# Will this change to a Trainium2 kernel pass its check?

The kernel runs 3 model parts in a row (beit, qwen317, starcoder3) on the 8 cores of one Trainium2 chip. It is written with Tile and Bass and kept as a source tree under src/, which a build step joins into one file. The check builds it, runs it in the instruction-level simulator with the race detector on, and compares the outputs with a reference. The source before the change passes.

## The change

~~~diff
--- a/src/beit/attention.py
+++ b/src/beit/attention.py
@@ -3,9 +3,8 @@
 from src.common.arena import narrow, narrow16, wide
 from src.common.evac import by_act, by_dve
 from src.common.matmul import flip
-from src.common.softmax import peak, weigh
+from src.common.softmax import divide, peak
 from src.common.stream import landed
-from src.common.warm import warm
 def ready(k, turned):
     nc, s = k.nc, k.s
     for n in turned[:-1]:
@@ -24,21 +23,26 @@
     peak(k, u, wide(k, w)[:, :640], (s.pw, 2 * w + 2), (s.fw[w % 2], 2), probs(k, u))
 def probs(k, u):
     return k.t.bp[:, u // 2 % 2, u % 2, :]
-def turn(k, n, u, e):
-    k.nc.tensor.wait_ge(k.s.sp, u + 1)
+def turn(k, n, u, w, e):
+    k.nc.tensor.wait_ge(k.s.fw[w % 2], 2 * (w // 2) + 2)
     flip(k, n, probs(k, u), range(5))
     (by_act if e else by_dve)(k, k.t.bpts[:, e, :], narrow16(k, n)[:, :640], (k.s.pn, n + 1), k.s.fn[n % 4])
-def mix(k, n, n0):
+def mix(k, n, n0, u):
     nc, s, t = k.nc, k.s, k.t
     nc.tensor.wait_ge(s.fn[n % 4], n // 4)
     bank = narrow(k, n)[:, :128]
     for e in range(2):
-        rows = slice(64 * e, 64 * e + 64)
-        nc.tensor.wait_ge(s.fn[(n0 + e) % 4], (n0 + e) // 4 + 1)
+        nc.tensor.wait_ge(s.fn[n0[e] % 4], n0[e] // 4 + 1)
         for r in range(5):
-            last = nc.tensor.matmul(bank[rows, :], t.bqkv[:, r, 256 + 64 * e:320 + 64 * e], t.bpts[:, e, r * 128:r * 128 + 128], start=r == 0, stop=r == 4)
+            last = nc.tensor.matmul(bank[:, 64 * e:64 * e + 64], t.bpts[:, e, r * 128:r * 128 + 128], t.bqkv[:, r, 256 + 64 * e:320 + 64 * e], start=r == 0, stop=r == 4)
     last.then_inc(s.pn, 1)
-    by_act(k, t.bmix[:], bank, (s.pn, n + 1), s.fn[n % 4])
+    halves = lambda x: x.rearrange("q (e d) -> q e d", e=2)
+    divide(k, u, u // 2, halves(bank), halves(t.bmixq[:]), (s.pn, n + 1), s.fn[n % 4])
+def turn_mixed(k, n, mixed):
+    nc, s, t = k.nc, k.s, k.t
+    nc.tensor.wait_ge(s.fn[mixed % 4], mixed // 4 + 1)
+    flip(k, n, t.bmixq[:], range(1))
+    by_act(k, t.bmix[:], narrow16(k, n)[:, :128], (s.pn, n + 1), s.fn[n % 4])
 def project(k, n, m, mixed):
     nc, s, t = k.nc, k.s, k.t
     for i in range(2):
@@ -46,42 +50,41 @@
         nc.tensor.wait_ge(s.fn[q % 4], q // 4)
         nc.tensor.wait_ge(s.fn[mixed % 4], mixed // 4 + 1)
         nc.tensor.matmul(narrow(k, q), t.bmix[:], t.bo_w[:, i * 512:i * 512 + 512], start=True, stop=True).then_inc(s.pn, 1)
-        by_act(k, tiles_of(k, "bpart", (m,))[:, 0, i * 512:i * 512 + 512], narrow(k, q), (s.pn, q + 1), s.fn[q % 4])
+        (by_act if i else by_dve)(k, tiles_of(k, "bpart", (m,))[:, 0, i * 512:i * 512 + 512], narrow(k, q), (s.pn, q + 1), s.fn[q % 4])
 def send(k, x, tiles, ends):
     for n in ends:
         k.nc.gpsimd.wait_ge(k.s.fn[n % 4], n // 4 + 1)
     exchange.scatter(k, x, tiles_of(k, "bgot", tiles), tiles_of(k, "bpart", tiles))
 def run(k, at, order, sends, between, keys):
-    s, u, ends, turned = k.s, at.soft, {}, None
+    u, ends, turned = at.soft, {}, None
+    stage = lambda i, place, at: between.get((i, place), lambda at: at)(at)
     for i in range(-1, len(order) + 1):
-        w, row = at.w, u + 2 * i
-        live, ahead, behind = 0 <= i < len(order), i + 1 < len(order), turned is not None
-        before, turned = turned, None
+        w, row, before, turned = at.w, u + 2 * i, turned, []
+        live, ahead = 0 <= i < len(order), i + 1 < len(order)
         for e in range(2):
             if ahead:
                 score(k, w + e, row + 2 + e, order[i + 1], e, keys)
-            if behind and e == 0:
+            if before and e == 0:
                 mixed = at.n
-                mix(k, mixed, before)
+                mix(k, mixed, before, row - 2)
+                at = stage(i, "m", at._replace(n=at.n + 1))
+            if live:
+                turned.append(at.n)
+                turn(k, at.n, row + e, made + e, e)
                 at = at._replace(n=at.n + 1)
-                at = between.get((i, "m"), lambda at: at)(at)
-            if live:
-                turned = at.n if e == 0 else turned
-                turn(k, at.n, row + e, e)
+            if before and e == 0:
+                flipped = at.n
+                turn_mixed(k, flipped, mixed)
                 at = at._replace(n=at.n + 1)
-        if ahead:
-            for e in range(2):
-                weigh(k, row + 2 + e, (s.fw[(w + e) % 2], 2 * ((w + e) // 2) + 2), probs(k, row + 2 + e))
-        at = between.get((i, "t"), lambda at: at)(at._replace(w=w + 2 * ahead))
-        if i < 1:
-            warm(k, at.n, 2 - 3 * i)
-        if behind:
+        made = w
+        at = stage(i, "t", at._replace(w=w + 2 * ahead))
+        if before:
             m, last = order[i - 1], at.n
-            project(k, last, m, mixed)
+            project(k, last, m, flipped)
             at, ends[m] = at._replace(n=last + 2), (last, last + 1)
             if m in sends:
                 x, tiles = sends[m]
                 send(k, x, tiles, [q for j in tiles for q in ends[j]])
-        at = between.get((i, "p"), lambda at: at)(at)
+        at = stage(i, "p", at)
     return at._replace(soft=u + 2 * len(order)), ends
 
--- a/src/beit/ln.py
+++ b/src/beit/ln.py
@@ -1,5 +1,5 @@
+from src.beit.plan import vec
 from src.common.arena import narrow16
-from src.common.evac import by_act
 from src.common.stream import landed
 from src.common.types import AF, OP
 def stats(k, m):
@@ -18,16 +18,26 @@
 def scale(k, m, slot):
     nc, s, t = k.nc, k.s, k.t
     if m >= 2:
-        nc.vector.wait_ge(s.pn, slot["T", m - 2] + 1)
+        nc.vector.wait_ge(s.pn, slot["T", m - 2] + 2)
     nc.vector.wait_ge(s.br, 2 * m + 2)
     nc.vector.tensor_scalar(t.bxn[:, m % 2], t.bx[:, m], t.bmv[:, m, 0:1], t.brs[:, m:m + 1], op0=OP.subtract, op1=OP.mult).then_inc(s.bx, 1)
 def turn(k, m, n):
     nc, s, t = k.nc, k.s, k.t
-    nc.tensor.wait_ge(s.fn[n % 4], n // 4)
     nc.tensor.wait_ge(s.bx, m + 1)
-    bank = narrow16(k, n)
-    for j in range(8):
-        last = nc.tensor.transpose(bank[:, j * 128:j * 128 + 128], t.bxn[:, m % 2, j::8], t.ident[:])
-    last.then_inc(s.pn, 1)
-    by_act(k, t.bh0[:, :, m * 128:m * 128 + 128], bank.rearrange("p (j q) -> p j q", j=8), (s.pn, n + 1), s.fn[n % 4])
+    for q, eng in ((n, nc.vector), (n + 1, nc.scalar)):
+        nc.tensor.wait_ge(s.fn[q % 4], q // 4)
+        some = range(4 * (q - n), 4 * (q - n) + 4)
+        bank = lambda j: narrow16(k, q)[:, j % 4 * 128:j % 4 * 128 + 128]
+        for j in some:
+            last = nc.tensor.transpose(bank(j), t.bxn[:, m % 2, j::8], t.ident[:])
+        last.then_inc(s.pn, 1)
+        eng.wait_ge(s.cd, 7)
+        eng.wait_ge(s.pn, q + 1)
+        for j in some:
+            out, g, b = t.bh0[:, j, m * 128:m * 128 + 128], vec(k, "g_a")[:, j:j + 1], vec(k, "b_a")[:, j:j + 1]
+            if eng is nc.vector:
+                last = nc.vector.tensor_scalar(out, bank(j), g, b, op0=OP.mult, op1=OP.add)
+            else:
+                last = nc.scalar.activation(out, bank(j), AF.Identity, bias=b, scale=g)
+        last.then_inc(s.fn[q % 4], 1)
 
--- a/src/beit/plan.py
+++ b/src/beit/plan.py
@@ -6,7 +6,7 @@
 VECTORS = ("g_a", "b_a", "b_o", "ls_a", "g_m", "b_m", "b_down", "ls_m")
 ROWS = [
     *stack(1_920, 0, 9, ("bvec", [128, 64], BF), ("bvecf", [128, 64], F32), ("lsbo", [128, 8], F32), ("lsbd", [128, 8], F32),
-           ("mx", [128, 4], F32), ("rs", [128, 4], F32), ("nsum", [128, 64], F32), ("nrstd", [128, 64], F32),
+           ("mx", [128, 8], F32), ("rs", [128, 8], F32), ("nsum", [128, 64], F32), ("nrstd", [128, 64], F32),
            ("bst", [128, 2, 2, 6], F32), ("bmv", [128, 5, 2], F32), ("brs", [128, 5], F32), ("brow", [1, 512], BF)),
     *stack(arena.BEIT_W, 0, 1, ("bqkv_w", [128, 3, 8, 128], BF), ("bo_w", [128, 1024], BF)),
     *stack(arena.BEIT_W + 8_192, 0, 4, ("bup_w", [128, 8, 512], BF), ("bdown_w", [128, 4, 1024], BF)),
@@ -16,7 +16,7 @@
     *stack(arena.ACTS + 6_144, 1, 2, ("bgot_l", [128, 2, 1024], BF)),
     *stack(arena.ACTS + 10_240, 1, 4, ("bhall_r", [128, 384, 8], BF)),
     *stack(arena.ACTS + 16_384, 1, 2, ("bhall_l", [128, 256, 8], BF)),
-    *stack(arena.ACTS + 20_480, 1, 1, ("bpts", [128, 2, 640], BF), ("bmix", [128, 128], BF)),
+    *stack(arena.ACTS + 20_480, 1, 1, ("bpts", [128, 2, 640], BF), ("bmixq", [128, 128], BF), ("bmix", [128, 128], BF)),
     *stack(arena.ACTS + 24_576, 0, 4, ("bpart_r", [128, 3, 1024], BF)),
     *stack(arena.ACTS + 30_720, 0, 2, ("bpart_l", [128, 2, 1024], BF)),
     *stack(arena.ACTS + 34_816, 0, 7, ("bxt", [128, 80, 8], F32)),
@@ -24,7 +24,6 @@
     *stack(arena.ACTS + 38_656, 0, 1, ("bqkv", [128, 5, 384], BF), ("bqkt", [128, 3, 640], BF), ("bpos", [128, 2, 1152], BF), ("bp", [128, 2, 2, 640], BF)),
     *stack(arena.ACTS + 38_656, 2, 4, ("bhr", [128, 2, 512], BF), ("bhidt", [128, 2, 512], BF)),
     *stack(arena.ACTS + 56_064, 0, 0, ("bxr", [80, 1024], BF), ("bbias", [1, 384], BF)),
-    *stack(12_288, 0, 0, ("bbrow", [1, 384], BF)),
     *stack(arena.ACTS + 56_064, 1, 7, ("nx", [128, 512], F32), ("nsq", [128, 512], F32)),
     *stack(16_384, 2, 9, ("by", [128, 80, 8], BF)),
     *stack(arena.ACTS + 60_160, 5, 9, ("brows", [80, 1024], BF)),
--- a/src/beit/qkv.py
+++ b/src/beit/qkv.py
@@ -8,13 +8,15 @@
 from src.common.types import AF, OP
 from src.common.warm import warm
 VEC, VEC2 = 16 * 5, 16 * 16
-ORDER = "S0 S1 X0 T0 W4 X1 V0 B0 T1 W2 S2 Q0 S3 X2 S4 X3 Q1 T2 F0 X4 T3 T4 Q2 F1 Q3 F2 Q4 F3 F4".split()
+ORDER = "S0 S1 X0 V0 T0 X1 T1 W4 S2 Q0 S3 X2 Q1 T2 F0 X3 S4 T3 Q2 X4 T4 F1 Q3 F2 Q4 F3 F4".split()
+GROUPS = {"T": 2, "Q": 1, "F": 1}
 BY_DVE = (2, 3, 4)
 def run(k, at):
     nc, s, t = k.nc, k.s, k.t
-    groups = [g for g in ORDER if g[0] in "BTQF"]
-    slot = {(g[0], int(g[1])): at.n + i for i, g in enumerate(groups)}
-    for i, g in enumerate(ORDER):
+    slot, n = {}, at.n
+    for g in ORDER:
+        slot[g[0], int(g[1])], n = n, n + GROUPS.get(g[0], 0)
+    for g in ORDER:
         kind, m = g[0], int(g[1])
         if kind == "S":
             ln.stats(k, m)
@@ -24,16 +26,14 @@
             nc.vector.wait_ge(s.vec, VEC)
             nc.vector.tensor_copy(t.bvecf[:, :16], t.bvec[:, :16]).then_inc(s.cd, 1)
         elif kind == "W":
-            warm(k, at.n + sum(x[0] in "BTQF" for x in ORDER[:i]), m)
+            warm(k, slot["W", m], m)
         elif kind == "T":
             ln.turn(k, m, slot["T", m])
-        elif kind == "B":
-            fold_norm(k, slot["B", 0])
         elif kind == "Q":
-            product(k, m, slot["Q", m], slot["T", m], slot["B", 0])
+            product(k, m, slot["Q", m], slot["T", m])
         else:
             turn_heads(k, m, slot["F", m], slot["Q", m])
-    return at._replace(n=at.n + len(groups)), [slot["F", m] for m in range(5)]
+    return at._replace(n=n), [slot["F", m] for m in range(5)]
 def vectors(k):
     nc, s, t = k.nc, k.s, k.t
     nc.gpsimd.wait_ge(s.vec2, VEC2)
@@ -42,32 +42,15 @@
     nc.gpsimd.wait_ge(s.cp, 7)
     nc.gpsimd.tensor_tensor(t.lsbo[:], vec(k, "ls_a"), vec(k, "b_o"), op=OP.mult).then_inc(s.cp, 1)
     nc.gpsimd.tensor_tensor(t.lsbd[:], vec(k, "ls_m"), vec(k, "b_down"), op=OP.mult).then_inc(s.cp, 1)
-def fold_norm(k, n):
+def product(k, m, n, turned):
     nc, s, t = k.nc, k.s, k.t
+    nc.tensor.wait_ge(s.fn[n % 4], n // 4)
+    for q in (turned, turned + 1):
+        nc.tensor.wait_ge(s.fn[q % 4], q // 4 + 1)
     nc.tensor.wait_ge(s.vec, VEC)
     landed(k, nc.tensor, "bwq", "bwk", "bwv")
-    nc.tensor.wait_ge(s.fn[n % 4], n // 4)
-    bias = vec(k, "b_a", f32=False)
-    bank = narrow(k, n)[:1, :384]
-    for j in range(8):
-        nc.tensor.matmul(bank, bias[:, j:j + 1], t.bqkv_w[:, :, j, :], start=j == 0, stop=False).then_inc(s.bw, 1)
-    nc.tensor.matmul(bank, t.one[:, :1], t.bbias[:], start=False, stop=True).then_inc(s.pn, 1)
-    for eng, some in ((nc.vector, range(6)), (nc.scalar, range(6, 8))):
-        eng.wait_ge(s.cd, 7)
-        for j in some:
-            w, g = t.bqkv_w[:, :, j, :], vec(k, "g_a")[:, j:j + 1]
-            eng.wait_ge(s.bw, j + 1)
-            last = nc.vector.tensor_scalar(w, w, g, None, op0=OP.mult) if eng is nc.vector else nc.scalar.activation(w, w, AF.Copy, scale=g)
-        last.then_inc(s.cd, 1)
-    by_dve(k, t.bbrow[:], bank, (s.pn, n + 1), s.fn[n % 4])
-def product(k, m, n, turned, bias):
-    nc, s, t = k.nc, k.s, k.t
-    nc.tensor.wait_ge(s.fn[n % 4], n // 4)
-    nc.tensor.wait_ge(s.fn[turned % 4], turned // 4 + 1)
-    nc.tensor.wait_ge(s.fn[bias % 4], bias // 4 + 1)
-    nc.tensor.wait_ge(s.cd, 9)
     bank = narrow(k, n)[:, :384]
-    accumulate(k, bank, lambda j: t.bh0[:, j, m * 128:m * 128 + 128], lambda j: t.bqkv_w[:, :, j, :], 8, t.bbrow[:]).then_inc(s.pn, 1)
+    accumulate(k, bank, lambda j: t.bh0[:, j, m * 128:m * 128 + 128], lambda j: t.bqkv_w[:, :, j, :], 8, t.bbias[:]).then_inc(s.pn, 1)
     (by_dve if m in BY_DVE else by_act)(k, t.bqkv[:, m, :], bank, (s.pn, n + 1), s.fn[n % 4])
 def turn_heads(k, m, n, made):
     nc, s, t = k.nc, k.s, k.t
--- a/src/common/sems.py
+++ b/src/common/sems.py
@@ -10,8 +10,8 @@
         ld=many("ld", LOADS),
         vec=one("vec"), vec2=one("vec2"), own=one("own"),
         cp=one("cp"), cd=one("cd"),
-        bs=one("bs"), bm=one("bm"), br=one("br"), bx=one("bx"), bw=one("bw"),
-        sx=one("sx"), sr=one("sr"), sp=one("sp"),
+        bs=one("bs"), bm=one("bm"), br=one("br"), bx=one("bx"),
+        sx=one("sx"), sr=one("sr"), sp=one("sp"), sd=one("sd"),
         nd=one("nd"), na=one("na"),
         rd=one("rd"), ra=one("ra"),
         ga=one("ga"), gd=one("gd"),
--- a/src/common/softmax.py
+++ b/src/common/softmax.py
@@ -1,16 +1,24 @@
 from src.common.types import AF, AX, OP
+from src.common.vectors import wide
 def peak(k, u, scores, full, free, p):
     nc, s = k.nc, k.s
-    mx, rs = k.t.mx[:, u % 4:u % 4 + 1], k.t.rs[:, u % 4:u % 4 + 1]
+    mx, rs = k.t.mx[:, u % 8:u % 8 + 1], k.t.rs[:, u % 8:u % 8 + 1]
     nc.vector.wait_ge(*full)
     nc.vector.tensor_reduce(mx, scores, axis=AX.X, op=OP.max, negate=True).then_inc(s.sx, 1)
     nc.scalar.wait_ge(s.sx, u + 1)
     nc.scalar.activation(p, scores, AF.Exp, bias=mx, accum_out=rs).then_inc(*free)
-def weigh(k, u, freed, p):
+def weigh(k, u, i, freed, p):
     nc, s = k.nc, k.s
-    rs = k.t.rs[:, u % 4:u % 4 + 1]
+    rs = k.t.rs[:, u % 8:u % 8 + 1]
     nc.vector.wait_ge(*freed)
     nc.vector.reciprocal(rs, rs).then_inc(s.sr, 1)
-    nc.vector.wait_ge(s.sr, u + 1)
+    nc.vector.wait_ge(s.sr, i + 1)
     nc.vector.tensor_scalar(p, p, rs, None, op0=OP.mult).then_inc(s.sp, 1)
+def divide(k, u, i, mixed, out, full, free):
+    nc, s = k.nc, k.s
+    rs = k.t.rs[:, u % 8:u % 8 + 2]
+    nc.vector.wait_ge(*full)
+    nc.vector.reciprocal(rs, rs).then_inc(s.sd, 1)
+    nc.vector.wait_ge(s.sd, i + 1)
+    nc.vector.tensor_tensor(out, mixed, wide(rs, mixed.shape[2]), op=OP.mult).then_inc(free, 1)
 
--- a/src/order/front.py
+++ b/src/order/front.py
@@ -21,7 +21,7 @@
             return at
         return stage
     between = {
-        (1, "p"): lambda at: b_res.start(k, at),
+        (-1, "p"): lambda at: b_res.start(k, at),
         (3, "t"): lambda at: b_mlp.enter_sum(k, at, (0,), (3,), 0),
         (4, "m"): lambda at: b_mlp.enter_center(k, at, (3,), 0),
         (4, "t"): finish(3, (3,), 0),
--- a/src/order/qwen.py
+++ b/src/order/qwen.py
@@ -6,7 +6,6 @@
 from src.starcoder3 import plan as star, tokens as s_tok
 def attention(k, at, turned0, turned4):
     nc, s = k.nc, k.s
-    u = at.soft
     at = q_qkv.product(k, at, 0, 8)
     at = q_qkv.rotate(k, at, 0)
     at = b_mlp.down(k, at, 0, 2, turned0, 2, (0,))
@@ -21,7 +20,7 @@
     at = q_attn.score(k, at, 0, n)
     at = q_qkv.product(k, at, 1, 9)
     n = at.n
-    at = q_attn.turn(k, at, 0, u)
+    at = q_attn.turn(k, at, 0)
     turned1 = at.n
     at = b_mlp.turn(k, at, 3, one)
     at = q_attn.mix(k, at, 0, n)
@@ -43,7 +42,7 @@
     norm.table(k)
     at = q_tok.enter_sum(k, at, 0, 10)
     n = at.n
-    at = q_attn.turn(k, at, 1, u + 2)
+    at = q_attn.turn(k, at, 1)
     turned2 = at.n
     at = b_mlp.turn(k, at, 4, two)
     at = q_tok.enter_finish(k, at, 0, 13)
--- a/src/qwen317/attention.py
+++ b/src/qwen317/attention.py
@@ -18,13 +18,13 @@
         peak(k, at.soft + e, bank[:, :wd], (s.pn, n + 1), (s.fn[n % 4], 1), p)
     for e in range(2):
         n = at.n + e
-        weigh(k, at.soft + e, (s.fn[n % 4], n // 4 + 1), t.qp[:, 2 * m + e, :wd])
+        weigh(k, at.soft + e, 2 * m + e, (s.fn[n % 4], n // 4 + 1), t.qp[:, 2 * m + e, :wd])
     return at._replace(n=at.n + 2, soft=at.soft + 2)
-def turn(k, at, m, u):
+def turn(k, at, m):
     nc, s, t, n, b = k.nc, k.s, k.t, at.n, m + 1
     bank = narrow16(k, n)
     nc.tensor.wait_ge(s.fn[n % 4], n // 4)
-    nc.tensor.wait_ge(s.sp, u + 2)
+    nc.tensor.wait_ge(s.sp, 2 * m + 2)
     for e in range(2):
         for r in range(b):
             i = (e * b + r) * 128
~~~

## Review

The diff rewrites src/beit/attention.py so that softmax weights are divided after the mix. In the old file, which waits guarded bp, bpts, bmix and the wide banks before the change, and in what order does each engine receive its work?

~~~text
$ cat -n src/beit/attention.py | sed -n '1,80p'
1	from src.beit.plan import tiles_of
2	from src.common import exchange
3	from src.common.arena import narrow, narrow16, wide
4	from src.common.evac import by_act, by_dve
5	from src.common.matmul import flip
6	from src.common.softmax import peak, weigh
7	from src.common.stream import landed
8	from src.common.warm import warm
9	def ready(k, turned):
10	    nc, s = k.nc, k.s
11	    for n in turned[:-1]:
12	        nc.tensor.wait_ge(s.fn[n % 4], n // 4 + 1)
13	    nc.tensor.wait_ge(s.cp, 4)
14	    landed(k, nc.tensor, "bpos", "bo_w")
15	def score(k, w, u, m, e, keys):
16	    nc, s, t = k.nc, k.s, k.t
17	    nc.tensor.wait_ge(s.fw[w % 2], 2 * (w // 2))
18	    for a, b in ((0, 512), (512, 640)):
19	        bank = wide(k, w)[:, a:b]
20	        if a:
21	            nc.tensor.wait_ge(s.fn[keys % 4], keys // 4 + 1)
22	        nc.tensor.matmul(bank, t.bqkt[:, e, m * 128:m * 128 + 128], t.bqkt[:, 2, a:b], start=True, stop=False)
23	        nc.tensor.matmul(bank, t.flip[:], t.bpos[:, e, 512 - 128 * m + a:512 - 128 * m + b], start=False, stop=True).then_inc(s.pw, 1)
24	    peak(k, u, wide(k, w)[:, :640], (s.pw, 2 * w + 2), (s.fw[w % 2], 2), probs(k, u))
25	def probs(k, u):
26	    return k.t.bp[:, u // 2 % 2, u % 2, :]
27	def turn(k, n, u, e):
28	    k.nc.tensor.wait_ge(k.s.sp, u + 1)
29	    flip(k, n, probs(k, u), range(5))
30	    (by_act if e else by_dve)(k, k.t.bpts[:, e, :], narrow16(k, n)[:, :640], (k.s.pn, n + 1), k.s.fn[n % 4])
31	def mix(k, n, n0):
32	    nc, s, t = k.nc, k.s, k.t
33	    nc.tensor.wait_ge(s.fn[n % 4], n // 4)
34	    bank = narrow(k, n)[:, :128]
35	    for e in range(2):
36	        rows = slice(64 * e, 64 * e + 64)
37	        nc.tensor.wait_ge(s.fn[(n0 + e) % 4], (n0 + e) // 4 + 1)
38	        for r in range(5):
39	            last = nc.tensor.matmul(bank[rows, :], t.bqkv[:, r, 256 + 64 * e:320 + 64 * e], t.bpts[:, e, r * 128:r * 128 + 128], start=r == 0, stop=r == 4)
40	    last.then_inc(s.pn, 1)
41	    by_act(k, t.bmix[:], bank, (s.pn, n + 1), s.fn[n % 4])
42	def project(k, n, m, mixed):
43	    nc, s, t = k.nc, k.s, k.t
44	    for i in range(2):
45	        q = n + i
46	        nc.tensor.wait_ge(s.fn[q % 4], q // 4)
47	        nc.tensor.wait_ge(s.fn[mixed % 4], mixed // 4 + 1)
48	        nc.tensor.matmul(narrow(k, q), t.bmix[:], t.bo_w[:, i * 512:i * 512 + 512], start=True, stop=True).then_inc(s.pn, 1)
49	        by_act(k, tiles_of(k, "bpart", (m,))[:, 0, i * 512:i * 512 + 512], narrow(k, q), (s.pn, q + 1), s.fn[q % 4])
50	def send(k, x, tiles, ends):
51	    for n in ends:
52	        k.nc.gpsimd.wait_ge(k.s.fn[n % 4], n // 4 + 1)
53	    exchange.scatter(k, x, tiles_of(k, "bgot", tiles), tiles_of(k, "bpart", tiles))
54	def run(k, at, order, sends, between, keys):
55	    s, u, ends, turned = k.s, at.soft, {}, None
56	    for i in range(-1, len(order) + 1):
57	        w, row = at.w, u + 2 * i
58	        live, ahead, behind = 0 <= i < len(order), i + 1 < len(order), turned is not None
59	        before, turned = turned, None
60	        for e in range(2):
61	            if ahead:
62	                score(k, w + e, row + 2 + e, order[i + 1], e, keys)
63	            if behind and e == 0:
64	                mixed = at.n
65	                mix(k, mixed, before)
66	                at = at._replace(n=at.n + 1)
67	                at = between.get((i, "m"), lambda at: at)(at)
68	            if live:
69	                turned = at.n if e == 0 else turned
70	                turn(k, at.n, row + e, e)
71	                at = at._replace(n=at.n + 1)
72	        if ahead:
73	            for e in range(2):
74	                weigh(k, row + 2 + e, (s.fw[(w + e) % 2], 2 * ((w + e) // 2) + 2), probs(k, row + 2 + e))
75	        at = between.get((i, "t"), lambda at: at)(at._replace(w=w + 2 * ahead))
76	        if i < 1:
77	            warm(k, at.n, 2 - 3 * i)
78	        if behind:
79	            m, last = order[i - 1], at.n
80	            project(k, last, m, mixed)
~~~

The old file orders turn by sp, rows of a wide bank by fw, and mix by fn. The diff also widens mx and rs by 16 bytes each in the stack from 1_920 and drops bbrow. Which address does that stack reach, and what else is listed around it?

~~~text
$ cat -n src/beit/plan.py | sed -n '1,60p'
1	from concourse import bass
2	from src.common import arena
3	from src.common.arena import stack
4	from src.common.stream import by_features, by_rows
5	from src.common.types import BF, F32
6	VECTORS = ("g_a", "b_a", "b_o", "ls_a", "g_m", "b_m", "b_down", "ls_m")
7	ROWS = [
8	    *stack(1_920, 0, 9, ("bvec", [128, 64], BF), ("bvecf", [128, 64], F32), ("lsbo", [128, 8], F32), ("lsbd", [128, 8], F32),
9	           ("mx", [128, 4], F32), ("rs", [128, 4], F32), ("nsum", [128, 64], F32), ("nrstd", [128, 64], F32),
10	           ("bst", [128, 2, 2, 6], F32), ("bmv", [128, 5, 2], F32), ("brs", [128, 5], F32), ("brow", [1, 512], BF)),
11	    *stack(arena.BEIT_W, 0, 1, ("bqkv_w", [128, 3, 8, 128], BF), ("bo_w", [128, 1024], BF)),
12	    *stack(arena.BEIT_W + 8_192, 0, 4, ("bup_w", [128, 8, 512], BF), ("bdown_w", [128, 4, 1024], BF)),
13	    *stack(arena.ACTS, 0, 0, ("bx", [128, 5, 1024], BF), ("bh0", [128, 8, 640], BF), ("bxn", [128, 2, 1024], BF)),
14	    *stack(arena.ACTS, 1, 2, ("bgot_r", [128, 3, 1024], BF)),
15	    *stack(6_144, 4, 7, ("blate", [128, 3, 1024], BF)),
16	    *stack(arena.ACTS + 6_144, 1, 2, ("bgot_l", [128, 2, 1024], BF)),
17	    *stack(arena.ACTS + 10_240, 1, 4, ("bhall_r", [128, 384, 8], BF)),
18	    *stack(arena.ACTS + 16_384, 1, 2, ("bhall_l", [128, 256, 8], BF)),
19	    *stack(arena.ACTS + 20_480, 1, 1, ("bpts", [128, 2, 640], BF), ("bmix", [128, 128], BF)),
20	    *stack(arena.ACTS + 24_576, 0, 4, ("bpart_r", [128, 3, 1024], BF)),
21	    *stack(arena.ACTS + 30_720, 0, 2, ("bpart_l", [128, 2, 1024], BF)),
22	    *stack(arena.ACTS + 34_816, 0, 7, ("bxt", [128, 80, 8], F32)),
23	    *stack(arena.ACTS + 37_376, 0, 4, ("bhs", [128, 80, 8], BF)),
24	    *stack(arena.ACTS + 38_656, 0, 1, ("bqkv", [128, 5, 384], BF), ("bqkt", [128, 3, 640], BF), ("bpos", [128, 2, 1152], BF), ("bp", [128, 2, 2, 640], BF)),
25	    *stack(arena.ACTS + 38_656, 2, 4, ("bhr", [128, 2, 512], BF), ("bhidt", [128, 2, 512], BF)),
26	    *stack(arena.ACTS + 56_064, 0, 0, ("bxr", [80, 1024], BF), ("bbias", [1, 384], BF)),
27	    *stack(12_288, 0, 0, ("bbrow", [1, 384], BF)),
28	    *stack(arena.ACTS + 56_064, 1, 7, ("nx", [128, 512], F32), ("nsq", [128, 512], F32)),
29	    *stack(16_384, 2, 9, ("by", [128, 80, 8], BF)),
30	    *stack(arena.ACTS + 60_160, 5, 9, ("brows", [80, 1024], BF)),
31	]
32	def loads(k, part):
33	    ins, t = k.ins, k.t
34	    x = lambda m: (f"bx{m}", [(t.bx[:, m, :], ins["beit_x"][m * 128:m * 128 + 128, :])], None)
35	    if part == 0:
36	        for m in range(2):
37	            yield x(m)
38	        for i, n in enumerate("qkv"):
39	            yield f"bw{n}", [(t.bqkv_w[:, i], ins[f"beit_w_{n}"].rearrange("(p j) n -> p j n", j=8))], None
40	        for m in range(2, 5):
41	            yield x(m)
42	        return
43	    rows = [ins["beit_pos_bias"][e:e + 1, 0:1152] for e in range(2)]
44	    yield "bpos", [(t.bpos[:, e, :], bass.AP(row.tensor, row.offset, [[1, 128], [1, 1152]])) for e, row in enumerate(rows)], None
45	    yield "bo_w", [(t.bo_w[:], ins["beit_w_o"][:, :])], None
46	def own_rows(k, eng):
47	    pid = eng.partition_id()
48	    for m in range(5):
49	        eng.dma_start(k.t.bxr[16 * m:16 * m + 16, :], k.ins["beit_x"][bass.ds(pid * 16 + m * 128, 16), :]).then_inc(k.s.own, 16)
50	def mlp_loads(k):
51	    ins, t = k.ins, k.t
52	    yield "bup_w", by_features(t.bup_w, ins["beit_w_up"], 0), None
53	    yield "bdown_w", by_rows(t.bdown_w, ins["beit_w_down"], 0), None
54	def vec(k, name, f32=True):
55	    i = VECTORS.index(name)
56	    return (k.t.bvecf if f32 else k.t.bvec)[:, 8 * i:8 * i + 8]
57	def tiles_of(k, name, tiles):
58	    if name == "blate":
59	        return k.t.blate[:]
60	    last = tiles[0] >= 3
~~~

mx and rs grow in the stack from 1_920, which also holds brow. Where is stack defined, which rows or regions of the plans use literal addresses, and who uses brow and bbrow?

~~~text
$ grep -rnE 'def stack|stack\([0-9]|\(\"[a-z0-9_]+\", [0-9]|_000|^[A-Z_0-9]+ = [0-9(]|4_096|brow\b' src
src/main.py:2:ALL = ("core_a", "core_b", "hbm")
src/starcoder3/config.py:1:WIDTH = 3072
src/starcoder3/config.py:3:EPS = 1
src/starcoder3/plan.py:7:    *stack(14_848, 0, 9, ("srow", [1, 768], BF)),
src/starcoder3/plan.py:8:    *stack(17_664, 0, 9, ("pick", [33, 32], BF)),
src/starcoder3/plan.py:22:PIECES = ((0, 1, 27), (1, 3, 28), (3, 4, 29), (4, 5, 32), (5, 6, 33))
src/starcoder3/plan.py:23:UNDER_OUT = ("qact", "qhr", "qhidt", "qn", "qsw", "qv", "qkt", "qp", "bqkv_w", "bo_w", "bup_w", "bdown_w", "sup1_w")
src/qwen317/config.py:2:SCALE = 0.088388348
src/qwen317/config.py:3:EPS = 0
src/qwen317/plan.py:5:VECTORS = ("qwen317_g_a", "qwen317_g_m", "starcoder3_g_m", "starcoder3_b_m")
src/qwen317/plan.py:6:STARTS = (0, 16, 32, 56, 80)
src/qwen317/plan.py:9:    *stack(4_160, 0, 9, ("qvec", [128, 80], BF), ("qvecf", [128, 80], F32), ("qms", [128, 2, 3], F32), ("qy", [128, 32, 16], BF)),
src/qwen317/plan.py:19:    *stack(6_144, 2, 3, ("qz", [128, 256, 8], BF)),
src/qwen317/plan.py:32:        for n, a, b in (("q", 0, 256), ("k", 256, 384), ("v", 384, 512)):
src/common/first.py:2:NODE = 128
src/common/first.py:4:LANDED = 8 * SENT
src/common/arena.py:3:SBUF = 212_640
src/common/arena.py:5:def stack(offset, born, dies, *items):
src/common/consts.py:6:) + stack(13_824, 0, 9, ("zeros", [128, 512], BF))
src/common/sems.py:2:LOADS = 10
src/common/sems.py:3:EXCHANGES = 34
src/common/sems.py:9:        fw=many("fw", 2), fn=many("fn", 4),
src/common/sems.py:21:        credit=many("credit", 2), credit_sent=many("credit_sent", 2),
src/order/start.py:17:    nc.gpsimd.dma_start(t.brow[:], k.ins["beit_b_up"][:].unsqueeze(0)).then_inc(s.vec2, 16)
src/beit/config.py:1:LAST = (3, 4)
src/beit/config.py:2:REST = (0, 1, 2)
src/beit/config.py:3:WIDTH = 1024
src/beit/config.py:4:SCALE = 0.125
src/beit/config.py:5:EPS = 0
src/beit/mlp.py:36:    accumulate(k, narrow(k, n), lambda j: tiles_of(k, "bhall", (m,))[:, :, j], lambda j: t.bup_w[:, j, :], 8, t.brow[:]).then_inc(s.pn, 1)
src/beit/plan.py:6:VECTORS = ("g_a", "b_a", "b_o", "ls_a", "g_m", "b_m", "b_down", "ls_m")
src/beit/plan.py:8:    *stack(1_920, 0, 9, ("bvec", [128, 64], BF), ("bvecf", [128, 64], F32), ("lsbo", [128, 8], F32), ("lsbd", [128, 8], F32),
src/beit/plan.py:10:           ("bst", [128, 2, 2, 6], F32), ("bmv", [128, 5, 2], F32), ("brs", [128, 5], F32), ("brow", [1, 512], BF)),
src/beit/plan.py:15:    *stack(6_144, 4, 7, ("blate", [128, 3, 1024], BF)),
src/beit/plan.py:27:    *stack(12_288, 0, 0, ("bbrow", [1, 384], BF)),
src/beit/plan.py:29:    *stack(16_384, 2, 9, ("by", [128, 80, 8], BF)),
src/beit/qkv.py:12:BY_DVE = (2, 3, 4)
src/beit/qkv.py:62:    by_dve(k, t.bbrow[:], bank, (s.pn, n + 1), s.fn[n % 4])
src/beit/qkv.py:70:    accumulate(k, bank, lambda j: t.bh0[:, j, m * 128:m * 128 + 128], lambda j: t.bqkv_w[:, :, j, :], 8, t.bbrow[:]).then_inc(s.pn, 1)
src/build.py:14:NAME = (SRC / "NAME").read_text().strip()
(42 lines in all)
~~~

The rows give the stack a term sum of 2_204 bytes when no item is padded (128, 256, 32, 32, 32, 32, 256, 256, 96, 40, 20, 1_024), so 1_920 plus that is 4_124; qwen317/plan.py:9 begins at 4_160. The grep found stack at common/arena.py:5. Does stack pad items, and does anything refuse an overlap?

~~~text
$ cat -n src/common/arena.py | sed -n '1,50p'
1	from types import SimpleNamespace
2	from src.common.types import BF, F32
3	SBUF = 212_640
4	FIXED, BEIT_W, ACTS, QWEN_W = 0, 18_432, 43_008, 113_664
5	def stack(offset, born, dies, *items):
6	    rows = []
7	    for name, shape, dtype in items:
8	        size = 4 if dtype is F32 else 2
9	        for d in shape[1:]:
10	            size *= d
11	        rows.append((name, shape, dtype, offset, -(-size // 32) * 32, born, dies))
12	        offset += -(-size // 32) * 32
13	    return rows
14	def check(rows):
15	    for i, (name, _, _, at, size, born, dies) in enumerate(rows):
16	        assert at + size <= SBUF, (name, at + size)
17	        for other, _, _, at2, size2, born2, dies2 in rows[:i]:
18	            assert name != other and (at + size <= at2 or at2 + size2 <= at or dies < born2 or dies2 < born), (name, other)
19	def place(nc, base, rows):
20	    check(rows)
21	    return SimpleNamespace(**{name: nc.alloc_sbuf_tensor_at(name, shape, dtype, offset=base + at) for name, shape, dtype, at, *_ in rows})
22	def wide(k, w):
23	    return k.psum[:, w % 2 * 1024:w % 2 * 1024 + 1024]
24	def narrow(k, n):
25	    b = 4 + n % 4
26	    return k.psum[:, b * 512:b * 512 + 512]
27	def narrow16(k, n):
28	    return narrow(k, n).bitcast(BF)
~~~

In the diff ln.turn makes the Vector and Scalar engines wait for cd at 7 while fold_norm, which added 2 to cd, goes away. Grep showed stack rows in common/consts.py:6. Does that file increment cd and cp, how often, and where do its tiles lie?

~~~text
$ cat -n src/common/consts.py | sed -n '1,50p'
1	from src.common.arena import stack
2	from src.common.types import AX, BF, F32, OP
3	ROWS = stack(
4	    0, 0, 9, ("ident", [128, 128], BF), ("flip", [128, 128], BF), ("mask", [128, 128], BF), ("sel", [128, 16], BF),
5	    ("ones", [128, 128], F32), ("one", [1, 128], BF), ("eps", [128, 2], F32),
6	) + stack(13_824, 0, 9, ("zeros", [128, 512], BF))
7	def build(k):
8	    nc, s, t = k.nc, k.s, k.t
9	    for i, (m, value, pattern, base, op, fill) in enumerate((
10	        (t.ident, 1.0, [[-1, 128]], 0, OP.is_equal, 0.0),
11	        (t.flip, 1.0, [[1, 128]], -127, OP.is_equal, 0.0),
12	        (t.mask, 0.0, [[-1, 128]], 0, OP.is_ge, -1e30),
13	    )):
14	        nc.gpsimd.memset(m[:], value).then_inc(s.cp, 1)
15	        nc.gpsimd.wait_ge(s.cp, 2 * i + 1)
16	        nc.gpsimd.affine_select(
17	            out=m[:], in_=m[:], pattern=pattern, base=base, channel_multiplier=1, compare_op=op, fill=fill,
18	        ).then_inc(s.cp, 1)
19	    for e in range(2):
20	        nc.vector.memset(t.bqkt[64 - 64 * e:128 - 64 * e, e, :], 0.0)
21	    nc.vector.memset(t.pick[32:33, :], 1.0)
22	    nc.vector.memset(t.zeros[:], 0.0).then_inc(s.cd, 1)
23	    nc.vector.memset(t.ones[:], 1.0).then_inc(s.cd, 1)
24	    nc.vector.memset(t.one[:], 1.0).then_inc(s.cd, 1)
25	    nc.vector.memset(t.eps[:, 0:1], 1e-6).then_inc(s.cd, 1)
26	    nc.vector.memset(t.eps[:, 1:2], 1e-5).then_inc(s.cd, 1)
27	    nc.vector.wait_ge(s.cp, 2)
28	    with nc.allow_low_precision("each sum is of one 1 and seven 0"):
29	        nc.vector.tensor_copy(t.pick[:32, :], t.ident[:32, :32])
30	        nc.vector.tensor_reduce(t.sel[:], t.ident[:].rearrange("k (r p) -> k p r", p=16), axis=AX.X, op=OP.add).then_inc(s.cd, 1)
~~~

Which lines name cd, bw, sr, sp, sd, bx, the soft counter, weigh, peak, bxr, bbias, nsq or warm?

~~~text
$ grep -rnE 's\.(cd|bw|sr|sp|sd|bx)\b|soft|weigh|peak\(|\b(bbias|nsq|bxr)\b|warm\(' src
src/starcoder3/mlp.py:7:from src.starcoder3.plan import up_weight
src/starcoder3/mlp.py:16:    left, right, first = lambda j: (t.shall0, t.shall1)[m][:, :, j], lambda j: up_weight(k, j, cols), 0
src/starcoder3/mlp.py:29:    weight, piece = getattr(t, f"sdown{i}_w"), slice(1024 * i, 1024 * i + 1024)
src/starcoder3/mlp.py:33:    project.down(k, w, lambda c: t.shidt[:, m, c * 128:c * 128 + 128], lambda c, cols: weight[:, c, cols], 6,
src/starcoder3/plan.py:35:def up_weight(k, j, cols):
src/qwen317/attention.py:4:from src.common.softmax import peak, weigh
src/qwen317/attention.py:18:        peak(k, at.soft + e, bank[:, :wd], (s.pn, n + 1), (s.fn[n % 4], 1), p)
src/qwen317/attention.py:21:        weigh(k, at.soft + e, (s.fn[n % 4], n // 4 + 1), t.qp[:, 2 * m + e, :wd])
src/qwen317/attention.py:22:    return at._replace(n=at.n + 2, soft=at.soft + 2)
src/qwen317/attention.py:27:    nc.tensor.wait_ge(s.sp, u + 2)
src/common/norm.py:30:    cent, sq = block(k.t.nx, o, t, c), block(k.t.nsq, o, t, c)
src/common/norm.py:42:    cent, sq = block(k.t.nx, o, t, c), block(k.t.nsq, o, t, c)
src/common/norm.py:55:    sq = block(k.t.nsq, o, t, c)
src/common/warm.py:2:def warm(k, n, count):
src/common/consts.py:22:    nc.vector.memset(t.zeros[:], 0.0).then_inc(s.cd, 1)
src/common/consts.py:23:    nc.vector.memset(t.ones[:], 1.0).then_inc(s.cd, 1)
src/common/consts.py:24:    nc.vector.memset(t.one[:], 1.0).then_inc(s.cd, 1)
src/common/consts.py:25:    nc.vector.memset(t.eps[:, 0:1], 1e-6).then_inc(s.cd, 1)
src/common/consts.py:26:    nc.vector.memset(t.eps[:, 1:2], 1e-5).then_inc(s.cd, 1)
src/common/consts.py:30:        nc.vector.tensor_reduce(t.sel[:], t.ident[:].rearrange("k (r p) -> k p r", p=16), axis=AX.X, op=OP.add).then_inc(s.cd, 1)
src/common/types.py:8:    soft: int = 0
src/common/softmax.py:2:def peak(k, u, scores, full, free, p):
src/common/softmax.py:9:def weigh(k, u, freed, p):
src/common/softmax.py:13:    nc.vector.reciprocal(rs, rs).then_inc(s.sr, 1)
src/common/softmax.py:14:    nc.vector.wait_ge(s.sr, u + 1)
src/common/softmax.py:15:    nc.vector.tensor_scalar(p, p, rs, None, op0=OP.mult).then_inc(s.sp, 1)
src/order/qwen.py:9:    u = at.soft
src/order/start.py:10:        nc.scalar.dma_start(t.bbias[:, i * 128:i * 128 + 128], k.ins[f"beit_b_{n}"][:].unsqueeze(0)).then_inc(s.vec, 16)
src/order/start.py:14:    nc.tensor.wait_ge(s.cd, 6)
src/order/start.py:15:    warm(k, 0, 12)
src/order/front.py:12:    nc.gpsimd.wait_ge(s.bx, 5)
src/order/front.py:44:    warm(k, at.n, 3)
src/order/front.py:72:    warm(k, at.n, 3)
src/order/front.py:74:    warm(k, at.n, 4)
src/beit/plan.py:26:    *stack(arena.ACTS + 56_064, 0, 0, ("bxr", [80, 1024], BF), ("bbias", [1, 384], BF)),
src/beit/plan.py:28:    *stack(arena.ACTS + 56_064, 1, 7, ("nx", [128, 512], F32), ("nsq", [128, 512], F32)),
src/beit/plan.py:49:        eng.dma_start(k.t.bxr[16 * m:16 * m + 16, :], k.ins["beit_x"][bass.ds(pid * 16 + m * 128, 16), :]).then_inc(k.s.own, 16)
src/beit/ln.py:13:    nc.scalar.wait_ge(s.cd, 6)
src/beit/ln.py:23:    nc.vector.tensor_scalar(t.bxn[:, m % 2], t.bx[:, m], t.bmv[:, m, 0:1], t.brs[:, m:m + 1], op0=OP.subtract, op1=OP.mult).then_inc(s.bx, 1)
src/beit/ln.py:27:    nc.tensor.wait_ge(s.bx, m + 1)
(56 lines in all)
~~~

Arena lines 11 and 12 pad each item to 32 bytes, so mx and rs keep 32 bytes each and the stack still ends at 4_160; consts adds 6 to cd and V0 adds 1, making 7. The diff moves b_res.start in order/front.py from (1, p) to (-1, p). What precedes it there?

~~~text
$ cat -n src/order/front.py | sed -n '1,80p'
1	from src.beit import attention as b_attn, mlp as b_mlp, qkv as b_qkv, residual as b_res
2	from src.common import exchange, gains, norm
3	from src.common.evac import by_act
4	from src.common.stream import landed
5	from src.common.types import At
6	from src.common.warm import warm
7	from src.qwen317 import plan as qwen, tables, tokens as q_tok
8	def attention(k):
9	    nc, s = k.nc, k.s
10	    at, turned = b_qkv.run(k, At())
11	    b_qkv.vectors(k)
12	    nc.gpsimd.wait_ge(s.bx, 5)
13	    exchange.grant(k, 0)
14	    tables.build(k)
15	    nc.gpsimd.wait_ge(s.credit[0], 16)
16	    b_attn.ready(k, turned)
17	    def finish(x, tiles, place):
18	        def stage(at):
19	            at, step = b_mlp.enter_finish(k, at, tiles, place)
20	            b_mlp.gather(k, x, tiles, step)
21	            return at
22	        return stage
23	    between = {
24	        (1, "p"): lambda at: b_res.start(k, at),
25	        (3, "t"): lambda at: b_mlp.enter_sum(k, at, (0,), (3,), 0),
26	        (4, "m"): lambda at: b_mlp.enter_center(k, at, (3,), 0),
27	        (4, "t"): finish(3, (3,), 0),
28	        (4, "p"): lambda at: b_mlp.enter_sum(k, at, (1,), (4,), 16),
29	        (5, "m"): lambda at: b_mlp.enter_center(k, at, (4,), 16),
30	        (5, "p"): finish(7, (4,), 16),
31	    }
32	    at, ends = b_attn.run(k, at, (3, 4, 0, 1, 2), {3: (0, (3,)), 4: (1, (4,)), 1: (2, (0, 1))}, between, turned[-1])
33	    b_attn.send(k, 30, (2,), ends[2])
34	    return at
35	def handover(k, at):
36	    nc, s, t = k.nc, k.s, k.t
37	    w, g = t.qqkv_w, qwen.vec(k, "qwen317_g_a")
38	    b_mlp.table(k)
39	    for eng in (nc.scalar, nc.vector):
40	        eng.wait_ge(s.cp, 8)
41	        landed(k, eng, "qwq", "qwk", "qwv")
42	    gains.by_act(k, w, g, 8, range(4))
43	    gains.merge(k, w, g, 8, range(4))
44	    warm(k, at.n, 3)
45	    three = at.n
46	    at = b_mlp.up(k, at, 3, 3)
47	    b_mlp.activate(k, 0, three)
48	    at = b_mlp.enter_sum(k, at, (2,), (0, 1), 32)
49	    step = at.dve
50	    turned3 = at.n
51	    at = b_mlp.turn(k, at, 0, three, by_act)
52	    gains.by_act(k, w, g, 8, range(4, 8))
53	    gains.merge(k, w, g, 8, range(4, 8))
54	    four = at.n
55	    at = b_mlp.up(k, at, 4, 7)
56	    b_mlp.activate(k, 1, four)
57	    norm.table(k)
58	    at = b_mlp.enter_center(k, at, (0, 1), 32, step)
59	    step = at.dve
60	    at = b_mlp.down(k, at, 3, 0, turned3, 0)
61	    b_mlp.send(k, 5, (3,), (at.w - 1,))
62	    turned4 = at.n
63	    at = b_mlp.turn(k, at, 1, four)
64	    at, step = b_mlp.enter_finish(k, at, (0, 1), 32, step)
65	    b_mlp.gather(k, 4, (0, 1), step)
66	    at = b_mlp.enter_sum(k, at, (30,), (2,), 0)
67	    step = at.dve
68	    at = b_mlp.down(k, at, 4, 1, turned4, 1)
69	    b_mlp.send(k, 6, (4,), (at.w - 1,))
70	    at = b_mlp.enter_center(k, at, (2,), 0, step)
71	    step = at.dve
72	    warm(k, at.n, 3)
73	    at = q_tok.depart(k, at, 0, 5, 16)
74	    warm(k, at.n, 4)
75	    at = q_tok.arrive(k, at, 0, 8, 16)
76	    at, step = b_mlp.enter_finish(k, at, (2,), 0, step)
77	    b_mlp.gather(k, 31, (2,), step)
78	    b_mlp.table(k)
79	    zero = at.n
80	    at = b_mlp.up(k, at, 0, 4)
~~~

The moved b_res.start belongs to the beit residual module by its alias. Which banks, tiles and semaphores does start use, and does it rely on anything that was done before (1, p)?

~~~text
$ cat -n src/beit/residual.py | sed -n '1,50p'
1	from src.beit.plan import vec
2	from src.common.arena import narrow
3	from src.common.norm import block
4	from src.common.types import OP
5	from src.common.vectors import long
6	def start(k, at):
7	    nc, s, t = k.nc, k.s, k.t
8	    nc.tensor.wait_ge(s.own, 80)
9	    for i, (a, b) in enumerate(((0, 48), (48, 80))):
10	        n = at.n + i
11	        bank = narrow(k, n)[:, :8 * (b - a)].rearrange("p (t j) -> p t j", j=8)
12	        nc.tensor.wait_ge(s.fn[n % 4], n // 4)
13	        for j in range(8):
14	            last = nc.tensor.matmul(bank[:, :, j], t.bxr[:, j::8], t.ident[:80, a:b], start=True, stop=True)
15	        last.then_inc(s.pn, 1)
16	        nc.vector.wait_ge(s.pn, n + 1)
17	        nc.vector.wait_ge(s.cp, 10)
18	        nc.vector.tensor_tensor(t.bxt[:, a:b, :], bank, long(t.lsbo[:], b - a), op=OP.add).then_inc(s.fn[n % 4], 1)
19	    for n in (at.n, at.n + 1):
20	        nc.vector.wait_ge(s.fn[n % 4], n // 4 + 1)
21	    return at._replace(n=at.n + 2)
22	def add(k, at, n, sums, scale, a, b, out, place):
23	    nc, s, t, q = k.nc, k.s, k.t, at.dve
24	    late = block(t.nx, place, b - a, 8)
25	    nc.vector.wait_ge(s.nd, q)
26	    nc.vector.wait_ge(s.pn, n + 1)
27	    nc.vector.tensor_tensor(late, sums, long(vec(k, scale), b - a), op=OP.mult).then_inc(s.fn[n % 4], 1)
28	    nc.vector.wait_ge(s.fn[n % 4], n // 4 + 1)
29	    nc.vector.tensor_tensor(out, t.bxt[:, a:b, :], late, op=OP.add).then_inc(s.nd, 1)
30	    return at._replace(dve=q + 1)
31	def add_bias(k, at, a, b):
32	    nc, s, t = k.nc, k.s, k.t
33	    nc.vector.wait_ge(s.nd, at.dve)
34	    nc.vector.tensor_tensor(t.bxt[:, a:b, :], t.bxt[:, a:b, :], long(t.lsbd[:], b - a), op=OP.add).then_inc(s.nd, 1)
35	    return at._replace(dve=at.dve + 1)
~~~

Which lines wait on cd, sp, sr, bw, fw or own, and where are wide(), flip and the evacuation helpers defined?

~~~text
$ grep -rnE 'wait_ge\(s\.(cd|sp|sr|bw|own|fw|cp)|s\.own|def (wide|flip|by_act|by_dve|accumulate|warm)|s\.fw|to_broadcast|soft=' src
src/starcoder3/tokens.py:28:    nc.tensor.wait_ge(s.fw[w % 2], 2 * (w // 2))
src/starcoder3/tokens.py:41:        (by_act if h else by_dve)(k, t.srows[:, 3 * m + i, half], wide(k, w)[:16, half], (s.pw, 2 * w + 1 + h), s.fw[w % 2])
src/starcoder3/tokens.py:42:    return at._replace(w=w + 1), (s.fw[w % 2], 2 * (w // 2) + 2)
src/starcoder3/mlp.py:15:        nc.tensor.wait_ge(s.fw[w % 2], 2 * (w // 2))
src/starcoder3/mlp.py:23:    nc.scalar.activation(t.shr[:, m, cols], bank, AF.Gelu_apprx_tanh).then_inc(s.fw[w % 2], 1)
src/starcoder3/mlp.py:25:    project.turn(k, at.n, k.t.shr[:, m, :], (range(4), range(4, 6))[piece], k.t.shidt[:, m, :], (k.s.fw[made % 2], 2 * (made // 2) + 1 + piece))
src/starcoder3/mlp.py:36:        nc.gpsimd.wait_ge(s.fw[w % 2], 2 * (w // 2) + 2)
src/qwen317/tokens.py:19:    nc.vector.tensor_copy(t.qx[:, own, :].rearrange("p t (h j) -> p t h j", h=2), y.unsqueeze(2).to_broadcast([128, 16, 2, 8])).then_inc(s.nd, 1)
src/qwen317/tables.py:9:    nc.gpsimd.wait_ge(s.cp, 11)
src/qwen317/tables.py:13:            wide = lambda x: x.unsqueeze(1).to_broadcast(size)
src/qwen317/mlp.py:14:        nc.tensor.wait_ge(s.fw[w % 2], 2 * (w // 2))
src/qwen317/mlp.py:22:        nc.scalar.activation(t.qact[:, m, cols], bank, AF.Silu).then_inc(s.fw[w % 2], 1)
src/qwen317/mlp.py:24:        nc.vector.wait_ge(s.fw[w_gate % 2], 2 * (w_gate // 2) + 2)
src/qwen317/mlp.py:26:        nc.vector.tensor_tensor(t.qhr[:, m, cols], t.qact[:, m, cols], bank, op=OP.mult).then_inc(s.fw[w % 2], 1)
src/qwen317/mlp.py:28:    project.turn(k, at.n, k.t.qhr[:, m, :], (range(4), range(4, 6))[piece], k.t.qhidt[:, m, :], (k.s.fw[made % 2], 2 * (made // 2) + 1 + piece))
src/qwen317/plan.py:51:        eng.dma_start(t.qg[:, i], ins[f"qwen317_{n}"][:].unsqueeze(0).to_broadcast([128, 128])).then_inc(sem, 16)
src/qwen317/attention.py:11:    nc.tensor.wait_ge(s.cp, 6)
src/qwen317/attention.py:22:    return at._replace(n=at.n + 2, soft=at.soft + 2)
src/qwen317/attention.py:27:    nc.tensor.wait_ge(s.sp, u + 2)
src/qwen317/attention.py:61:        k.nc.gpsimd.wait_ge(k.s.fw[w % 2], 2 * (w // 2) + 2)
src/qwen317/qkv.py:31:    nc.vector.wait_ge(s.cp, 12)
src/qwen317/qkv.py:39:    nc.vector.tensor_tensor(t.qrot[:, m, :].rearrange("t (h d) -> t h d", h=3), v, ms.unsqueeze(2).to_broadcast([128, 3, 128]), op=OP.mult).then_inc(s.rd, 1)
src/common/warm.py:2:def warm(k, n, count):
src/common/arena.py:22:def wide(k, w):
src/common/gains.py:2:def by_act(k, w, g, chunks, some):
src/common/project.py:12:        nc.tensor.wait_ge(s.fw[w % 2], 2 * (w // 2))
src/common/project.py:22:        (by_act if h else by_dve)(k, out[:, cols], wide(k, w)[:, cols], (s.pw, 2 * w + 1 + h), s.fw[w % 2])
src/common/evac.py:1:def by_act(k, out, bank, full, free):
src/common/evac.py:4:def by_dve(k, out, bank, full, free):
src/common/consts.py:15:        nc.gpsimd.wait_ge(s.cp, 2 * i + 1)
src/common/consts.py:27:    nc.vector.wait_ge(s.cp, 2)
src/common/vectors.py:10:    return v.unsqueeze(1).to_broadcast([128, t, v.shape[1]])
src/common/vectors.py:11:def wide(v, c):
src/common/vectors.py:12:    return v.unsqueeze(2).to_broadcast([128, v.shape[1], c])
src/common/matmul.py:2:def accumulate(k, out, left, right, n, row=None, first=0):
src/common/matmul.py:9:def accumulate_begin(k, out, left, right, n):
src/common/matmul.py:12:def flip(k, n, rows, blocks):
src/common/softmax.py:14:    nc.vector.wait_ge(s.sr, u + 1)
src/order/start.py:13:    nc.tensor.wait_ge(s.cp, 2)
src/order/start.py:14:    nc.tensor.wait_ge(s.cd, 6)
(55 lines in all)
~~~

residual.start waits for own at 80, cp at 10 and bank counts, and uses no wide bank. The list leaves the beit waits and flip open. Which lines name bw, a wait on cd, own_rows, transpose or a bank wait, and in which order are q_attn.score and q_attn.turn called?

~~~text
$ grep -rnE 's\.bw\b|wait_ge\(s\.cd|transpose\(|wait_ge\(s\.fn\[n % 4\], n // 4\)$|q_attn\.(score|turn)|own_rows|s\.b[smr]\b' src
src/qwen317/attention.py:15:        nc.tensor.wait_ge(s.fn[n % 4], n // 4)
src/qwen317/attention.py:26:    nc.tensor.wait_ge(s.fn[n % 4], n // 4)
src/qwen317/attention.py:31:            last = nc.tensor.transpose(bank[:, i:i + 128], t.qp[:, 2 * m + e, r * 128:r * 128 + 128], t.ident[:])
src/qwen317/attention.py:37:    nc.tensor.wait_ge(s.fn[n % 4], n // 4)
src/qwen317/qkv.py:10:    nc.tensor.wait_ge(s.fn[n % 4], n // 4)
src/common/norm.py:10:    nc.tensor.wait_ge(s.fn[n % 4], n // 4)
src/common/warm.py:4:    nc.tensor.wait_ge(s.fn[n % 4], n // 4)
src/common/rows.py:8:        nc.tensor.wait_ge(s.fn[n % 4], n // 4)
src/common/rows.py:10:            last = nc.tensor.transpose(narrow16(k, n)[:t, j * 128:j * 128 + 128], y[:, :, h * 8 + j], k.t.ident[:])
src/common/matmul.py:15:    nc.tensor.wait_ge(s.fn[n % 4], n // 4)
src/common/matmul.py:17:        last = nc.tensor.transpose(bank[:, i * 128:i * 128 + 128], rows[:, b * 128:b * 128 + 128], k.t.ident[:])
src/common/matmul.py:22:    nc.tensor.wait_ge(s.fn[n % 4], n // 4)
src/order/qwen.py:21:    at = q_attn.score(k, at, 0, n)
src/order/qwen.py:24:    at = q_attn.turn(k, at, 0, u)
src/order/qwen.py:38:    at = q_attn.score(k, at, 1, n)
src/order/qwen.py:46:    at = q_attn.turn(k, at, 1, u + 2)
src/order/start.py:14:    nc.tensor.wait_ge(s.cd, 6)
src/order/start.py:21:    beit.own_rows(k, nc.gpsimd)
src/beit/mlp.py:35:    nc.tensor.wait_ge(s.fn[n % 4], n // 4)
src/beit/plan.py:46:def own_rows(k, eng):
src/beit/ln.py:10:    nc.vector.bn_stats(t.bst[:, m % 2, 1], t.bx[:, m, 512:]).then_inc(s.bs, 1)
src/beit/ln.py:11:    nc.vector.wait_ge(s.bs, m + 1)
src/beit/ln.py:12:    nc.vector.bn_aggr(t.bmv[:, m], t.bst[:, m % 2]).then_inc(s.bm, 1)
src/beit/ln.py:13:    nc.scalar.wait_ge(s.cd, 6)
src/beit/ln.py:14:    nc.scalar.wait_ge(s.bm, m + 1)
src/beit/ln.py:15:    nc.scalar.activation(rs, t.bmv[:, m, 1:2], AF.Ln, bias=t.eps[:, 0:1], scale=1.0).then_inc(s.br, 1)
src/beit/ln.py:16:    nc.scalar.wait_ge(s.br, 2 * m + 1)
src/beit/ln.py:17:    nc.scalar.activation(rs, rs, AF.Exp, scale=-0.5).then_inc(s.br, 1)
src/beit/ln.py:22:    nc.vector.wait_ge(s.br, 2 * m + 2)
src/beit/ln.py:26:    nc.tensor.wait_ge(s.fn[n % 4], n // 4)
src/beit/ln.py:30:        last = nc.tensor.transpose(bank[:, j * 128:j * 128 + 128], t.bxn[:, m % 2, j::8], t.ident[:])
src/beit/attention.py:33:    nc.tensor.wait_ge(s.fn[n % 4], n // 4)
src/beit/qkv.py:49:    nc.tensor.wait_ge(s.fn[n % 4], n // 4)
src/beit/qkv.py:53:        nc.tensor.matmul(bank, bias[:, j:j + 1], t.bqkv_w[:, :, j, :], start=j == 0, stop=False).then_inc(s.bw, 1)
src/beit/qkv.py:56:        eng.wait_ge(s.cd, 7)
src/beit/qkv.py:59:            eng.wait_ge(s.bw, j + 1)
src/beit/qkv.py:65:    nc.tensor.wait_ge(s.fn[n % 4], n // 4)
src/beit/qkv.py:68:    nc.tensor.wait_ge(s.cd, 9)
src/beit/residual.py:12:        nc.tensor.wait_ge(s.fn[n % 4], n // 4)
~~~

The diff drops fold_norm and makes product read bbias with two turned slots. From the old qkv file, which counts do vectors, product and turn_heads increment and wait for, and what does turn_heads rely on?

~~~text
$ cat -n src/beit/qkv.py | sed -n '1,80p'
1	from src.beit import ln
2	from src.beit.plan import vec
3	from src.beit.config import SCALE
4	from src.common.arena import narrow, narrow16
5	from src.common.evac import by_act, by_dve
6	from src.common.matmul import accumulate, flip
7	from src.common.stream import landed
8	from src.common.types import AF, OP
9	from src.common.warm import warm
10	VEC, VEC2 = 16 * 5, 16 * 16
11	ORDER = "S0 S1 X0 T0 W4 X1 V0 B0 T1 W2 S2 Q0 S3 X2 S4 X3 Q1 T2 F0 X4 T3 T4 Q2 F1 Q3 F2 Q4 F3 F4".split()
12	BY_DVE = (2, 3, 4)
13	def run(k, at):
14	    nc, s, t = k.nc, k.s, k.t
15	    groups = [g for g in ORDER if g[0] in "BTQF"]
16	    slot = {(g[0], int(g[1])): at.n + i for i, g in enumerate(groups)}
17	    for i, g in enumerate(ORDER):
18	        kind, m = g[0], int(g[1])
19	        if kind == "S":
20	            ln.stats(k, m)
21	        elif kind == "X":
22	            ln.scale(k, m, slot)
23	        elif kind == "V":
24	            nc.vector.wait_ge(s.vec, VEC)
25	            nc.vector.tensor_copy(t.bvecf[:, :16], t.bvec[:, :16]).then_inc(s.cd, 1)
26	        elif kind == "W":
27	            warm(k, at.n + sum(x[0] in "BTQF" for x in ORDER[:i]), m)
28	        elif kind == "T":
29	            ln.turn(k, m, slot["T", m])
30	        elif kind == "B":
31	            fold_norm(k, slot["B", 0])
32	        elif kind == "Q":
33	            product(k, m, slot["Q", m], slot["T", m], slot["B", 0])
34	        else:
35	            turn_heads(k, m, slot["F", m], slot["Q", m])
36	    return at._replace(n=at.n + len(groups)), [slot["F", m] for m in range(5)]
37	def vectors(k):
38	    nc, s, t = k.nc, k.s, k.t
39	    nc.gpsimd.wait_ge(s.vec2, VEC2)
40	    nc.gpsimd.tensor_copy(t.bvecf[:, 16:], t.bvec[:, 16:]).then_inc(s.cp, 1)
41	    nc.gpsimd.tensor_copy(t.qvecf[:], t.qvec[:]).then_inc(s.cp, 1)
42	    nc.gpsimd.wait_ge(s.cp, 7)
43	    nc.gpsimd.tensor_tensor(t.lsbo[:], vec(k, "ls_a"), vec(k, "b_o"), op=OP.mult).then_inc(s.cp, 1)
44	    nc.gpsimd.tensor_tensor(t.lsbd[:], vec(k, "ls_m"), vec(k, "b_down"), op=OP.mult).then_inc(s.cp, 1)
45	def fold_norm(k, n):
46	    nc, s, t = k.nc, k.s, k.t
47	    nc.tensor.wait_ge(s.vec, VEC)
48	    landed(k, nc.tensor, "bwq", "bwk", "bwv")
49	    nc.tensor.wait_ge(s.fn[n % 4], n // 4)
50	    bias = vec(k, "b_a", f32=False)
51	    bank = narrow(k, n)[:1, :384]
52	    for j in range(8):
53	        nc.tensor.matmul(bank, bias[:, j:j + 1], t.bqkv_w[:, :, j, :], start=j == 0, stop=False).then_inc(s.bw, 1)
54	    nc.tensor.matmul(bank, t.one[:, :1], t.bbias[:], start=False, stop=True).then_inc(s.pn, 1)
55	    for eng, some in ((nc.vector, range(6)), (nc.scalar, range(6, 8))):
56	        eng.wait_ge(s.cd, 7)
57	        for j in some:
58	            w, g = t.bqkv_w[:, :, j, :], vec(k, "g_a")[:, j:j + 1]
59	            eng.wait_ge(s.bw, j + 1)
60	            last = nc.vector.tensor_scalar(w, w, g, None, op0=OP.mult) if eng is nc.vector else nc.scalar.activation(w, w, AF.Copy, scale=g)
61	        last.then_inc(s.cd, 1)
62	    by_dve(k, t.bbrow[:], bank, (s.pn, n + 1), s.fn[n % 4])
63	def product(k, m, n, turned, bias):
64	    nc, s, t = k.nc, k.s, k.t
65	    nc.tensor.wait_ge(s.fn[n % 4], n // 4)
66	    nc.tensor.wait_ge(s.fn[turned % 4], turned // 4 + 1)
67	    nc.tensor.wait_ge(s.fn[bias % 4], bias // 4 + 1)
68	    nc.tensor.wait_ge(s.cd, 9)
69	    bank = narrow(k, n)[:, :384]
70	    accumulate(k, bank, lambda j: t.bh0[:, j, m * 128:m * 128 + 128], lambda j: t.bqkv_w[:, :, j, :], 8, t.bbrow[:]).then_inc(s.pn, 1)
71	    (by_dve if m in BY_DVE else by_act)(k, t.bqkv[:, m, :], bank, (s.pn, n + 1), s.fn[n % 4])
72	def turn_heads(k, m, n, made):
73	    nc, s, t = k.nc, k.s, k.t
74	    nc.tensor.wait_ge(s.fn[made % 4], made // 4 + 1)
75	    flip(k, n, t.bqkv[:, m, :256], range(2))
76	    nc.scalar.wait_ge(s.pn, n + 1)
77	    for e in range(2):
78	        rows = slice(64 * e, 64 * e + 64)
79	        nc.scalar.activation(t.bqkt[rows, e, m * 128:m * 128 + 128], narrow16(k, n)[rows, :128], AF.Copy, scale=SCALE)
80	    nc.scalar.copy(t.bqkt[:, 2, m * 128:m * 128 + 128], narrow16(k, n)[:, 128:256]).then_inc(s.fn[n % 4], 1)
~~~

The diff reorders stats and scale (S4 now after X3) in ORDER and splits ln.turn in two banks. In the old ln file, do the br, bm and bs counts and the double-buffered bst and bxn still fit the new order?

~~~text
$ cat -n src/beit/ln.py | sed -n '1,40p'
1	from src.common.arena import narrow16
2	from src.common.evac import by_act
3	from src.common.stream import landed
4	from src.common.types import AF, OP
5	def stats(k, m):
6	    nc, s, t = k.nc, k.s, k.t
7	    rs = t.brs[:, m:m + 1]
8	    landed(k, nc.vector, f"bx{m}")
9	    nc.vector.bn_stats(t.bst[:, m % 2, 0], t.bx[:, m, :512])
10	    nc.vector.bn_stats(t.bst[:, m % 2, 1], t.bx[:, m, 512:]).then_inc(s.bs, 1)
11	    nc.vector.wait_ge(s.bs, m + 1)
12	    nc.vector.bn_aggr(t.bmv[:, m], t.bst[:, m % 2]).then_inc(s.bm, 1)
13	    nc.scalar.wait_ge(s.cd, 6)
14	    nc.scalar.wait_ge(s.bm, m + 1)
15	    nc.scalar.activation(rs, t.bmv[:, m, 1:2], AF.Ln, bias=t.eps[:, 0:1], scale=1.0).then_inc(s.br, 1)
16	    nc.scalar.wait_ge(s.br, 2 * m + 1)
17	    nc.scalar.activation(rs, rs, AF.Exp, scale=-0.5).then_inc(s.br, 1)
18	def scale(k, m, slot):
19	    nc, s, t = k.nc, k.s, k.t
20	    if m >= 2:
21	        nc.vector.wait_ge(s.pn, slot["T", m - 2] + 1)
22	    nc.vector.wait_ge(s.br, 2 * m + 2)
23	    nc.vector.tensor_scalar(t.bxn[:, m % 2], t.bx[:, m], t.bmv[:, m, 0:1], t.brs[:, m:m + 1], op0=OP.subtract, op1=OP.mult).then_inc(s.bx, 1)
24	def turn(k, m, n):
25	    nc, s, t = k.nc, k.s, k.t
26	    nc.tensor.wait_ge(s.fn[n % 4], n // 4)
27	    nc.tensor.wait_ge(s.bx, m + 1)
28	    bank = narrow16(k, n)
29	    for j in range(8):
30	        last = nc.tensor.transpose(bank[:, j * 128:j * 128 + 128], t.bxn[:, m % 2, j::8], t.ident[:])
31	    last.then_inc(s.pn, 1)
32	    by_act(k, t.bh0[:, :, m * 128:m * 128 + 128], bank.rearrange("p (j q) -> p j q", j=8), (s.pn, n + 1), s.fn[n % 4])
~~~

No printed listing shows the loads of bvec, so whether vec at 80 covers g_a and b_a stays open; start.py:10 shows the bbias loads raise vec. The check now has to show whether the whole changed kernel passes.

## Verdict

1. The change moves normalisation after mix, applies gain and bias in ln.turn, and starts the residual at (-1, p).
2. Memory: arena.py:11-12 pads to 32 bytes, so mx and rs keep their places. bpts, bmixq and bmix need 2_560 + 256 + 256 = 3_072 bytes from ACTS+20_480, below bpart_r at ACTS+24_576.
3. cd: consts.py:22-30 gives 6, V0 gives 1; ln waits for 7. The waits on 9 and on bw stood in qkv.py and leave with fold_norm.
4. turn waited for sp and now for fw, which peak raises after bp and rs are written. Rewriting that wide bank first needs the same count in score.
5. rs: tile 4 reuses rows of tile 0. turn_mixed waits for that divide, and score of tile 4 follows on the Tensor engine, so this is ordered. Tiles 0 to 4 give sd indexes 0 to 4.
6. Qwen: sr and sp now count only weigh, indexes 0 to 3, and turn waits for 2 and 4, in the call order 0, 1.
7. bmixq and bmix are rewritten after pn of later Tensor work, hence after their readers. matmul.py:15 guards the bank of flip.
8. scale waits for the second bank of T; product waits for both banks and vec.
9. residual.start needs own, cp 10 and banks; own_rows is issued in start.py:21.
10. Open: the exact vec loads in start.py and bf16 rounding; both are likely harmless.

Forecast: passes.

## The check

~~~text
tile_stack_beit_qwen317_starcoder3.py: 40 modules, 1472 lines
Relative error of output 0 in the simulator: 3.348e-03
Relative error of output 1 in the simulator: 4.889e-03
Relative error of output 2 in the simulator: 5.458e-03
1 passed
~~~

## What the pass rests on

The changed kernel passed with output errors of 3.348e-03, 4.889e-03 and 5.458e-03; the pass does not show why. The divided rows in bmixq now cross from the Vector engine to the Tensor engine through one wait in turn_mixed. Does the check find a fault when just that wait is taken away?

turn_mixed makes the Tensor engine wait for fn of the mixed bank, which divide raises on the Vector engine after it writes bmixq. The wait of flip at matmul.py:15 covers the reuse of its own bank, four slots back, whereas mixed is two slots back for the first tile. Without the wait the transpose can read bmixq before the divided rows are written. For the first tile those bytes belong to an unwritten tensor, over the range where bxn lay in phase 0.

~~~diff
--- a/src/beit/attention.py
+++ b/src/beit/attention.py
@@ -40,7 +40,6 @@
     divide(k, u, u // 2, halves(bank), halves(t.bmixq[:]), (s.pn, n + 1), s.fn[n % 4])
 def turn_mixed(k, n, mixed):
     nc, s, t = k.nc, k.s, k.t
-    nc.tensor.wait_ge(s.fn[mixed % 4], mixed // 4 + 1)
     flip(k, n, t.bmixq[:], range(1))
     by_act(k, t.bmix[:], narrow16(k, n)[:, :128], (s.pn, n + 1), s.fn[n % 4])
 def project(k, n, m, mixed):
~~~

The build should succeed, and the simulator should stop in the first BEiT tile at the transpose of bmixq: likely a read of bytes last written through bxn or uninitialized, otherwise a RaceCondition between divide and that transpose.

~~~text
tile_stack_beit_qwen317_starcoder3.py: 40 modules, 1471 lines
E   concourse.bass_interp.WorkerRaceCondition: Worker process crashed during simulation: 1 (exit code 1), 2 (exit code 1), 3 (exit code 1), 4 (exit code 1), 5 (exit code 1), 6 (exit code 1), 7 (exit code 1), 8 (exit code 1)
E   Worker 1 raised bass_rust.RaceCondition: Single-core race (core 0)
E   WRITE(timed_kernel/bmixq_127) without proper synchronization with prior op READ(timed_kernel/bmixq_127) which is PE instruction #173, but this WRITE is only synchronized with PE instructions through #167.
E   Prior Instruction I-879 :  PE Matmult wait:S[fn2]>=6 out=[dt.bfloat16@psum_set+6144:[[8192, 128], [1, 128]]] in=[dt.bfloat16@timed_kernel/ident_94_set:[[128, 128], [1, 128]], dt.bfloat16@timed_kernel/bmixq_127_set:[[128, 128], [1, 128]]] start_tensor_calc=True stop_tensor_calc=True is_transpose=True tile_size=(128, 128) tile_position=(0, 0)  update:S[pn]++1 layer=timed_kernel
E   Current Instruction I-868 : DVE TensorTensor wait:S[sd]>=1 out=[dt.bfloat16@timed_kernel/bmixq_127_set:[[128, 128], [1, 128]]] in=[dt.float32@psum_set+2048:[[4096, 128], [1, 128]], dt.float32@timed_kernel/rs_107_set:[[8, 128], [1, 2], [0, 64]]] op=AluOpType.mult  update:S[fn0]++1 layer=timed_kernel
E   Prior READ AP: PhysicalAccessPattern(ap=[[128, 128], [1, 128]], offset=0, dtype=dt.bfloat16, dynamic_ap_info=None, memref='timed_kernel/bmixq_127', memsetref='timed_kernel/bmixq_127_set', shape_register=None, bass_ap=None)
E   Current WRITE AP: PhysicalAccessPattern(ap=[[128, 128], [1, 128]], offset=0, dtype=dt.bfloat16, dynamic_ap_info=None, memref='timed_kernel/bmixq_127', memsetref='timed_kernel/bmixq_127_set', shape_register=None, bass_ap=None)
E   Shadow view of prior READ:420
E   Shadow view of current WRITE:420
E   Prior Instruction Traceback:
E     File "test_sim_stack_beit_qwen317_starcoder3.py", line 1161, in test_tile_stack_beit_qwen317_starcoder3
E       _rtest()
E     File "test_sim_stack_beit_qwen317_starcoder3.py", line 867, in test_tile_stack_beit_qwen317_starcoder3
E       _ret = tile_stack_beit_qwen317_starcoder3_kernel(tc, ins, outs)
E     File "src/main.py:14, in tile_stack_beit_qwen317_starcoder3_kernel
E       schedule__run(tc, ins, outs)
E     File "src/schedule.py:21, in schedule__run
E       at = order_front__attention(k)
E     File "src/order/front.py:32, in order_front__attention
E       at, ends = beit_attention__run(k, at, (3, 4, 0, 1, 2), {3: (0, (3,)), 4: (1, (4,)), 1: (2, (0, 1))}, between, turned[-1])
E     File "src/beit/attention.py:76, in beit_attention__run
E       beit_attention__turn_mixed(k, flipped, mixed)
E     File "src/beit/attention.py:43, in beit_attention__turn_mixed
E       common_matmul__flip(k, n, t.bmixq[:], range(1))
E     File "src/common/matmul.py:17, in common_matmul__flip
E       last = nc.tensor.transpose(bank[:, i * 128:i * 128 + 128], rows[:, b * 128:b * 128 + 128], k.t.ident[:])
E   Current Instruction Traceback:
E     File "test_sim_stack_beit_qwen317_starcoder3.py", line 1161, in test_tile_stack_beit_qwen317_starcoder3
E       _rtest()
E     File "test_sim_stack_beit_qwen317_starcoder3.py", line 867, in test_tile_stack_beit_qwen317_starcoder3
E       _ret = tile_stack_beit_qwen317_starcoder3_kernel(tc, ins, outs)
E     File "src/main.py:14, in tile_stack_beit_qwen317_starcoder3_kernel
E       schedule__run(tc, ins, outs)
E     File "src/schedule.py:21, in schedule__run
E       at = order_front__attention(k)
E     File "src/order/front.py:32, in order_front__attention
E       at, ends = beit_attention__run(k, at, (3, 4, 0, 1, 2), {3: (0, (3,)), 4: (1, (4,)), 1: (2, (0, 1))}, between, turned[-1])
E     File "src/beit/attention.py:68, in beit_attention__run
E       beit_attention__mix(k, mixed, before, row - 2)
E     File "src/beit/attention.py:40, in beit_attention__mix
...
E     File "src/common/softmax.py:23, in common_softmax__divide
E       nc.vector.tensor_tensor(out, mixed, common_vectors__wide(rs, mixed.shape[2]), op=common_types__OP.mult).then_inc(free, 1)
E   caused by RuntimeError: in instruction I-868: OpDebugInfo(OpDebugInfoData { op_name: None, tensorizer_id: None, filename: Some("tile_stack_beit_qwen317_starcoder3.py"), lineno: Some(287), bass_funcname: Some("common_softmax__divide"), kernel_name: Some("test_tile_stack_beit_qwen317_starcoder3:timed_kernel"), 
E   (The other workers' errors are in this exception's `raised`, and on stderr.)
1 failed
~~~

## Why

In src/beit/attention.py, mix calls divide (src/common/softmax.py), which writes bmixq on the Vector engine and then raises fn of the mixed bank; turn_mixed makes the Tensor engine wait for that count before it transposes bmixq. The changed kernel passed. With only that wait removed, Worker 1 raised RaceCondition: the DVE write of bmixq was not synchronized with the PE read of it, named as the prior operation. The runs do not isolate the other parts, such as the fw wait in turn, the cd count of 7 or the earlier residual.start.

In these sources, a Tensor read of the mixed rows follows a wait on the fn count that their writer raises: bmix in project before the change, bmixq in turn_mixed after it; dropping the latter wait failed.

Read before the verdict: src/beit/attention.py:1-80, src/beit/plan.py:1-60, src/common/arena.py:1-50, src/common/consts.py:1-50, src/order/front.py:1-80, src/beit/residual.py:1-50, src/beit/qkv.py:1-80, src/beit/ln.py:1-40.
